# Will this change to a Trainium2 kernel pass its check?

The kernel runs 3 model parts in a row (fnetb, mingru, cerebras) on the 8 cores of one Trainium2 chip. It is written with Tile and Bass and kept as a source tree under src/, which a build step joins into one file. The check builds it, runs it in the instruction-level simulator with the race detector on, and compares the outputs with a reference. The source before the change passes.

## The change

~~~diff
--- a/src/common/project.py
+++ b/src/common/project.py
@@ -1,11 +1,8 @@
-OWN, OTHER, BOTH = slice(0, 1), slice(1, 2), slice(0, 2)
-def width(slots):
-    return 128 * (slots.stop - slots.start)
-def tokens(slots):
-    return slice(128 * slots.start, 128 * slots.stop)
-def project(core, out, w, x, slots):
-    n, out = x.shape[2], out.rearrange("p (s t) -> p s t", s=slots.stop - slots.start)
+def tokens(slot):
+    return slice(128 * slot, 128 * slot + 128)
+def project(core, out, w, x, slot):
+    n = x.shape[2]
     for k in range(n):
-        ins = core.PE.matmul(out, lhsT=w(k), rhs=x[:, slots, k, :], start=k == 0, stop=k == n - 1, skip_group_check=True)
+        ins = core.PE.matmul(out, lhsT=w(k), rhs=x[:, slot, k, :], start=k == 0, stop=k == n - 1, skip_group_check=True)
     return ins
 
--- a/src/fnetb/config.py
+++ b/src/fnetb/config.py
@@ -1,5 +1,4 @@
 EPS = 1e-6
 COLUMNS = ("fnetb_g_a0", "fnetb_b_a0", "fnetb_b_m0up")
 GAIN, BIAS, UP_BIAS = COLUMNS
-SPLIT = 8
 
--- a/src/fnetb/up.py
+++ b/src/fnetb/up.py
@@ -1,37 +1,29 @@
 from concourse import mybir
 from src.common import ring
-from src.common.project import BOTH, OTHER, OWN, project, tokens, width
+from src.common.project import project, tokens
 from src.common.tick import wait, waits
-from src.fnetb.config import SPLIT, UP_BIAS
+from src.fnetb.config import UP_BIAS
 GELU = mybir.ActivationFunctionType.Gelu_apprx_tanh
-def order():
-    fours = [range(f, f + 4) for f in range(0, SPLIT, 4)]
-    yield from ([(f, OWN) for f in four] for four in fours)
-    yield from ([(f, BOTH), (f + 1, BOTH)] for f in range(SPLIT, 12, 2))
-    yield from ([(f, OTHER) for f in four] for four in fours)
 def up(core, xt, ready):
-    c, hidden = core, core.mem["hidden"]
+    c, hidden, done = core, core.mem["hidden"], []
     w = [c.stream.use(f"fup{k}") for k in range(6)]
-    waits(c.PE, ready[0])
-    for n, pieces in enumerate(order()):
-        i = 4 + n % 4
-        bank, at = ring.take(c, i), 0
-        if n == SPLIT // 4:
-            waits(c.PE, ready[1])
-        for f, slots in pieces:
-            size = width(slots)
-            ins = project(c, bank[:, at : at + size], lambda k: w[k][:, 128 * f : 128 * f + 128], xt, slots)
-            at += size
-        wait(c.ACT, c.pe, c.pe.by(ins))
-        at = 0
-        for f, slots in pieces:
-            size = width(slots)
-            ins = c.ACT.activation(hidden[:, f, tokens(slots)], bank[:, at : at + size], GELU, bias=c.columns.col(UP_BIAS, f), scale=1.0)
-            at += size
-        c.act.by(ins)
-        ring.done(c, i, c.act)
+    for slot in (0, 1):
+        waits(c.PE, ready[slot])
+        for n in range(3):
+            i = 4 + (3 * slot + n) % 4
+            bank = ring.take(c, i)
+            for j in range(4):
+                at = 128 * (4 * n + j)
+                ins = project(c, bank[:, 128 * j : 128 * j + 128], lambda k: w[k][:, at : at + 128], xt, slot)
+            wait(c.ACT, c.pe, c.pe.by(ins))
+            for j in range(4):
+                f = 4 * n + j
+                ins = c.ACT.activation(hidden[:, f, tokens(slot)], bank[:, 128 * j : 128 * j + 128], GELU, bias=c.columns.col(UP_BIAS, f), scale=1.0)
+            c.act.by(ins)
+            ring.done(c, i, c.act)
+        done.append([c.act.now])
     c.stream.free(*(f"fup{k}" for k in range(6)))
     c.holds(c.pe, xt, *c.bank[4:8])
     c.holds(c.act, hidden, c.mem["cols"])
-    return [c.act.now]
+    return done
 
--- a/src/mingru/gates.py
+++ b/src/mingru/gates.py
@@ -1,7 +1,7 @@
 from concourse import mybir
 from src.common import ring
-from src.common.project import BOTH, project
-from src.common.tick import wait
+from src.common.project import project
+from src.common.tick import wait, waits
 from src.mingru import scan
 from src.mingru.config import F_BIAS, OPEN, U_BIAS
 A, SIGMOID = mybir.AluOpType, mybir.ActivationFunctionType.Sigmoid
@@ -13,30 +13,38 @@
     c.holds(c.dve, out, c.mem["cols"])
 def weight(core, name, f):
     return lambda k: core.stream.by_name[f"{name}{k // 2}"].tensor[:, k % 2, 128 * f : 128 * f + 128]
-def forget_and_feed(core, xt):
+def forget_and_feed(core, xt, slot, ready):
     c, mem = core, core.mem
-    for k in range(3):
-        c.stream.use(f"gf{k}")
-        c.stream.use(f"gu{k}")
-    scanned = []
-    for f in range(6):
-        i, r = 5 + f % 3, f % 2
+    if slot == 0:
+        for k in range(3):
+            c.stream.use(f"gf{k}")
+            c.stream.use(f"gu{k}")
+    waits(c.PE, ready)
+    bias = mem["forget_bias"]
+    for n in range(3):
+        i = 5 + n
         bank = ring.take(c, i)
-        project(c, bank[:, 0:256], weight(c, "gf", f), xt, BOTH)
-        v = c.pe.by(project(c, bank[:, 256:512], weight(c, "gu", f), xt, BOTH))
-        wait(c.ACT, c.pe, v)
-        if f >= 2:
-            wait(c.ACT, c.dve, scanned[f - 2])
-        bias, decay, drop, feed = mem["forget_bias"], mem["decay"][:, r, :], mem["drop"][:, r, :], mem["feed"][:, r, :]
-        c.ACT.activation(decay, bank[:, 0:256], SIGMOID, bias=bias[:, f : f + 1], scale=1.0)
-        a = c.act.by(c.ACT.activation(drop, bank[:, 0:256], SIGMOID, bias=bias[:, 6 + f : 7 + f], scale=-1.0))
+        for j in range(4):
+            ins = project(c, bank[:, 128 * j : 128 * j + 128], weight(c, "gu" if j % 2 else "gf", 2 * n + j // 2), xt, slot)
+        wait(c.ACT, c.pe, c.pe.by(ins))
+        for j in (0, 1):
+            f, r = 2 * n + j, len(c.scanned) % 4
+            if len(c.scanned) >= 4:
+                wait(c.ACT, c.dve, c.scanned[-4])
+            decay, drop, feed = (mem[name][:, r, :] for name in ("decay", "drop", "feed"))
+            piece = bank[:, 256 * j : 256 * j + 128]
+            c.ACT.activation(decay, piece, SIGMOID, bias=bias[:, f : f + 1], scale=1.0)
+            a = c.act.by(c.ACT.activation(drop, piece, SIGMOID, bias=bias[:, 6 + f : 7 + f], scale=-1.0))
+            fed = lambda f=f, j=j, drop=drop, feed=feed: c.DVE.scalar_tensor_tensor(feed, bank[:, 256 * j + 128 : 256 * j + 256], c.columns.col(U_BIAS, f), drop, op0=A.add, op1=A.mult)
+            c.scanned.append((f, decay, feed, fed))
         wait(c.DVE, c.act, a)
-        fed = c.dve.by(c.DVE.scalar_tensor_tensor(feed, bank[:, 256:512], c.columns.col(U_BIAS, f), drop, op0=A.add, op1=A.mult))
+        for m in (-2, -1):
+            f, decay, feed, fed = c.scanned[m]
+            c.scanned[m] = scan.local(c, slot, f, decay, feed, c.dve.by(fed()))
         ring.done(c, i, c.dve)
-        scanned.append(scan.local(c, f, decay, feed, fed))
-    c.stream.free(*(f"g{n}{k}" for n in "fu" for k in range(3)))
+    if slot:
+        c.stream.free(*(f"g{n}{k}" for n in "fu" for k in range(3)))
     c.holds(c.pe, xt, *c.bank[5:8])
     c.holds(c.act, *c.names("decay", "drop", "forget_bias"), *c.bank[5:8])
-    c.holds(c.dve, *c.names("decay", "drop", "feed", "cols"))
-    return scan.ends(c)
+    c.holds(c.dve, *c.names("decay", "drop", "feed", "cols"), *c.bank[5:8])
 
--- a/src/mingru/plan.py
+++ b/src/mingru/plan.py
@@ -2,11 +2,11 @@
 LATER = 24576
 TENSORS = {
     "state": ("values", LATER, (128, 6, 256), F32), "product": ("values", LATER + 6144, (128, 6, 256), F32),
-    "decay": ("values", LATER + 12288, (128, 2, 256), F32), "drop": ("values", LATER + 14336, (128, 2, 256), F32),
-    "feed": ("values", LATER + 16384, (128, 2, 256), F32), "side": ("values", LATER + 18432, (128, 6, 256), BF),
+    "decay": ("values", LATER + 12288, (128, 4, 128), F32), "drop": ("values", LATER + 14336, (128, 4, 128), F32),
+    "feed": ("values", LATER + 16384, (128, 4, 128), F32), "side": ("values", LATER + 18432, (128, 6, 256), BF),
     "last": ("values", LATER + 22528, (128, 2, 12), F32),
     "step": ("values", LATER + 22624, (128, 12), F32), "carries": ("values", LATER + 23072, (128, 4, 12), F32),
-    "carry": ("values", LATER + 23264, (128, 2, 6), F32), "step_t": ("act", 35680, (12, 128), F32), "steps_t": ("act", 31584, (12, 8, 128), F32), "opened": ("act", 3072, (128, 2, 512), BF),
+    "carry": ("values", LATER + 23264, (128, 2, 6), F32), "step_t": ("act", 35680, (12, 128), F32), "steps_t": ("act", 31584, (12, 8, 128), F32), "opened": ("act", 3072, (128, 2, 256), BF),
     "forget_bias": ("const", 5376, (128, 12), F32), "out_bias": ("const", 3840, (1, 768), BF),
 }
 def pairs(ins, name):
--- a/src/mingru/scan.py
+++ b/src/mingru/scan.py
@@ -1,15 +1,11 @@
 from concourse import mybir
 from src.common.tick import wait
 A = mybir.AluOpType
-def local(core, f, decay, feed, fed):
-    c, V, mem = core, core.DVE, core.mem
-    slots = [slice(0, 128), slice(128, 256)]
-    for at in slots:
-        V.tensor_tensor_scan(mem["product"][:, f, at], decay[:, at], decay[:, at], 1.0, op0=A.mult, op1=A.bypass)
+def local(core, slot, f, decay, feed, fed):
+    c, V, mem, at = core, core.DVE, core.mem, slice(128 * slot, 128 * slot + 128)
+    V.tensor_tensor_scan(mem["product"][:, f, at], decay, decay, 1.0, op0=A.mult, op1=A.bypass)
     wait(V, c.dve, fed)
-    for at in slots:
-        ins = V.tensor_tensor_scan(mem["state"][:, f, at], decay[:, at], feed[:, at], 0.0, op0=A.mult, op1=A.add)
-    return c.dve.by(ins)
+    return c.dve.by(V.tensor_tensor_scan(mem["state"][:, f, at], decay, feed, 0.0, op0=A.mult, op1=A.add))
 def ends(core):
     c, V, mem = core, core.DVE, core.mem
     at_end = lambda t: mem[t][:].rearrange("p f (s t) -> p s f t", s=2)[:, :, :, 127]
--- a/src/mingru/sides.py
+++ b/src/mingru/sides.py
@@ -1,33 +1,27 @@
 from concourse import mybir
 from src.common import ring
-from src.common.project import BOTH, OTHER, OWN, project, tokens
+from src.common.project import project, tokens
 from src.common.tick import wait
 from src.mingru.gates import weight
 SILU = mybir.ActivationFunctionType.Silu
+def fill(core, xt, i, pieces):
+    bank = ring.take(core, i)
+    for n, (f, slot) in enumerate(pieces):
+        ins = project(core, bank[:, 128 * n : 128 * n + 128], weight(core, "gy", f), xt, slot)
+    return core.pe.by(ins)
 def begin(core, xt):
-    c = core
     for k in range(3):
-        c.stream.use(f"gy{k}")
-    bank = ring.take(c, 4)
-    for f in range(4):
-        ins = project(c, bank[:, 128 * f : 128 * f + 128], weight(c, "gy", f), xt, OWN)
-    return c.pe.by(ins)
+        core.stream.use(f"gy{k}")
+    return fill(core, xt, 4, [(f, 0) for f in range(4)])
 def end(core, xt, begun):
     c, side = core, core.mem["side"]
-    bank = ring.take(c, 5)
-    for f in range(4):
-        ins = project(c, bank[:, 128 * f : 128 * f + 128], weight(c, "gy", f), xt, OTHER)
-    counts = [begun, c.pe.by(ins)]
-    bank = ring.take(c, 6)
-    for f in (4, 5):
-        ins = project(c, bank[:, 256 * (f - 4) : 256 * (f - 4) + 256], weight(c, "gy", f), xt, BOTH)
-    counts.append(c.pe.by(ins))
+    counts = [begun, fill(c, xt, 5, [(4, 0), (4, 1), (5, 0), (5, 1)]), fill(c, xt, 6, [(f, 1) for f in range(4)])]
     c.stream.free(*(f"gy{k}" for k in range(3)))
-    for i, out in ((4, side[:, 0:4, tokens(OWN)]), (5, side[:, 0:4, tokens(OTHER)]), (6, side[:, 4:6, :])):
-        wait(c.ACT, c.pe, counts[i - 4])
-        n = 4 if i < 6 else 2
-        c.act.by(c.ACT.activation(out, c.bank[i][:].rearrange("p (a t) -> p a t", a=n), SILU))
-        ring.done(c, i, c.act)
+    outs = (side[:, 0:4, tokens(0)], side[:, 4:6, :], side[:, 0:4, tokens(1)])
+    for i, (v, out) in enumerate(zip(counts, outs)):
+        wait(c.ACT, c.pe, v)
+        c.act.by(c.ACT.activation(out, c.bank[4 + i][:].rearrange("p (a t) -> p a t", a=out.shape[1]), SILU))
+        ring.done(c, 4 + i, c.act)
     c.holds(c.pe, xt, *c.bank[4:8])
     c.holds(c.act, side)
     return c.act.n
--- a/src/mingru/up.py
+++ b/src/mingru/up.py
@@ -1,41 +1,26 @@
 from concourse import mybir
 from src.common import ring
-from src.common.project import BOTH, OTHER, OWN, project, tokens, width
+from src.common.project import project, tokens
 from src.common.tick import wait, waits
 A, SILU = mybir.AluOpType, mybir.ActivationFunctionType.Silu
-def weight(w, f):
-    return lambda k: w[k // 3][:, k % 3, 128 * f : 128 * f + 128]
-def multiply(core, banks, gate, up, opened, out, v):
-    c = core
-    wait(c.ACT, c.pe, v)
-    a = c.act.by(c.ACT.activation(opened, gate, SILU))
-    wait(c.DVE, c.act, a)
-    c.dve.by(c.DVE.tensor_tensor(out, up.rearrange("p (a t) -> p a t", a=2), opened.rearrange("p (a t) -> p a t", a=2), op=A.mult))
-    for i in banks:
-        ring.done(c, i, c.dve)
-    return c.dve.n
 def up(core, xt, ready):
-    c, mem = core, core.mem
+    c, mem, counts, last = core, core.mem, {}, [0, 0]
     w = {n: [c.stream.use(f"{n}{k}") for k in range(2)] for n in ("mg", "mu")}
-    steps = [(p, OWN) for p in (0, 1)] + [(p, BOTH) for p in (2, 3)] + [(p, OTHER) for p in (0, 1)]
-    counts, last = {}, [0, 0]
-    waits(c.PE, ready[0])
-    for n, (p, slots) in enumerate(steps):
-        if n == 2:
-            waits(c.PE, ready[1])
-        size, whole = width(slots), slots is BOTH
-        used = ((6, 7), (4, 5))[n - 2] if whole else ((4,), (5,), None, None, (6,), (7,))[n]
-        banks = [ring.take(c, i) for i in used]
-        for j, name in enumerate(("mg", "mu")):
-            for f in (0, 1):
-                at = size * f + (0 if whole else 2 * size * j)
-                ins = project(c, banks[j if whole else 0][:, at : at + size], weight(w[name], 2 * p + f), xt, slots)
-        v, r = c.pe.by(ins), n % 2
-        wait(c.ACT, c.dve, last[r])
-        gate, rest = (banks[0][:, 0:512], banks[1][:, 0:512]) if whole else (banks[0][:, 0:256], banks[0][:, 256:512])
-        last[r] = multiply(c, used, gate, rest, mem["opened"][:, r, 0 : 2 * size], mem["hidden"][:, 2 * p : 2 * p + 2, tokens(slots)], v)
-        for s in range(slots.start, slots.stop):
-            counts[p, s] = last[r]
+    two = lambda ap: ap.rearrange("p (a t) -> p a t", a=2)
+    for slot in (0, 1):
+        waits(c.PE, ready[slot])
+        for p in range(4):
+            bank, r = ring.take(c, 4 + p), p % 2
+            for j, name in enumerate(("mg", "mg", "mu", "mu")):
+                at = 128 * (2 * p + j % 2)
+                ins = project(c, bank[:, 128 * j : 128 * j + 128], lambda k: w[name][k // 3][:, k % 3, at : at + 128], xt, slot)
+            wait(c.ACT, c.pe, c.pe.by(ins))
+            wait(c.ACT, c.dve, last[r])
+            a = c.act.by(c.ACT.activation(mem["opened"][:, r, :], bank[:, 0:256], SILU))
+            wait(c.DVE, c.act, a)
+            ins = c.DVE.tensor_tensor(mem["hidden"][:, 2 * p : 2 * p + 2, tokens(slot)], two(bank[:, 256:512]), two(mem["opened"][:, r, :]), op=A.mult)
+            last[r] = counts[p, slot] = c.dve.by(ins)
+            ring.done(c, 4 + p, c.dve)
     c.stream.free(*(f"{n}{k}" for n in ("mg", "mu") for k in range(2)))
     c.holds(c.pe, xt, *c.bank[4:8])
     c.holds(c.act, mem["opened"], *c.bank[4:8])
--- a/src/schedule.py
+++ b/src/schedule.py
@@ -9,7 +9,7 @@
 from src.common.ready import preload, spare, warm
 from src.common.tick import wait, waits
 from src.fnetb import angles, columns, config as fnetb, down, finish, tables, tokens, up
-from src.mingru import carry, config as mingru, gates, out, sides, trail, up as gated
+from src.mingru import carry, config as mingru, gates, out, scan, sides, trail, up as gated
 F = mybir.ActivationFunctionType
 def run(tc, ins, outs):
     c = Core(tc, ins, outs)
@@ -57,8 +57,8 @@
     ready = turn_over(c, 0, summed, fnetb.EPS, True, xt, fnetb.GAIN, fnetb.BIAS, flips="", idle=24)
     hid = up.up(c, xt, ready)
     c.stream.pump()
-    sums.send(c, 1, down.product(c, 1, xt, hid))
-    down.product(c, 0, xt, hid)
+    sums.send(c, 1, down.product(c, 1, xt, hid[1]))
+    down.product(c, 0, xt, hid[0])
 def turn_over(c, e, ready, eps, centred, xt, gain, bias=None, keep=None, flips="", idle=0):
     pieces = norm.halves(c)
     v = norm.stats(c, pieces, eps, centred, ready, keep)
@@ -90,10 +90,11 @@
     c.holds(c.dve, mem["keep"])
     c.holds(c.act, mem["keep"])
     preload(c, F.Sigmoid)
-    waits(c.PE, ready[0])
+    c.scanned = []
+    gates.forget_and_feed(c, mem["xt1"], 0, ready[0])
     begun = sides.begin(c, mem["xt1"])
-    waits(c.PE, ready[1])
-    joined = carry.join(c, gates.forget_and_feed(c, mem["xt1"]))
+    gates.forget_and_feed(c, mem["xt1"], 1, ready[1])
+    joined = carry.join(c, scan.ends(c))
     sided = sides.end(c, mem["xt1"], begun)
     carry.exchange(c, joined)
     c.stream.pump()
~~~

## Review

The diff changes which pieces fill the PSUM banks taken and released through ring.take and ring.done in gates.py, sides.py and both up.py files. Which lines define these functions, and which lines in src/ take, release or otherwise name a bank?

~~~text
$ grep -rnE 'def take|def done|ring\.|c\.bank|core\.bank|\.bank\b' src
src/common/sums.py:8:            ins = c.PE.matmul(c.bank[2 * s + h][:, 0:384], lhsT=lhsT, rhs=rhs(h), start=i == 0, stop=i == len(terms) - 1)
src/common/sums.py:10:    c.holds(c.pe, c.bank[2 * s], c.bank[2 * s + 1])
src/common/sums.py:15:    a = c.act.by(c.ACT.copy(out[:, 0:384], c.bank[2 * s][:, 0:384]))
src/common/sums.py:17:    d = c.dve.by(c.DVE.tensor_copy(out[:, 384:768], c.bank[2 * s + 1][:, 0:384]))
src/common/sums.py:18:    c.holds(c.act, out, c.bank[2 * s])
src/common/sums.py:19:    c.holds(c.dve, out, c.bank[2 * s + 1])
src/common/sums.py:34:        ins = c.PE.matmul(c.bank[h][:, 0:384], lhsT=c.mem["ident"][:], rhs=came[:, 384 * h : 384 * h + 384], start=False, stop=True, skip_group_check=True)
src/common/sums.py:36:    c.holds(c.pe, came, c.mem["ident"], c.bank[0], c.bank[1])
src/common/flip.py:19:            ins = c.PE.matmul(c.bank[h][:, 128 * i : 128 * i + 128], lhsT=rows[:, at : at + 128], rhs=ident[:], start=True, stop=True)
src/common/flip.py:27:            ins = gained(c, h, xt[:, 0, j, :], c.bank[h][:, 128 * i : 128 * i + 128], c.columns.col(gain, j), c.columns.col(bias, j) if bias else None)
src/common/flip.py:29:        c.holds(tick, xt, c.bank[h], c.mem["cols"])
src/common/norm.py:7:    return [core.bank[h][:, 0:384] for h in (0, 1)]
src/common/core.py:16:        self.bank = self.mem.banks
src/common/columns.py:25:        v = c.pe.by(c.PE.matmul(c.bank[7][:, 0:n], lhsT=mem["vecs"][0:n, :], rhs=mem["ident"][0:n, 0:n], start=True, stop=True))
src/common/columns.py:27:        c.dve.by(c.DVE.tensor_copy(mem["cols"][:, 0:n], c.bank[7][:, 0:n]))
src/common/columns.py:29:        c.holds(c.pe, mem["vecs"], mem["ident"], c.bank[7])
src/common/columns.py:30:        c.holds(c.dve, mem["cols"], c.bank[7])
src/common/ring.py:2:def take(core, i):
src/common/ring.py:4:    return core.bank[i]
src/common/ring.py:5:def done(core, i, tick):
src/common/ring.py:7:    core.holds(tick, core.bank[i])
src/common/ready.py:3:    ident, out = core.mem["ident"][:], ring.take(core, i)[:, 0:128]
src/fnetb/down.py:9:        out, columns = c.bank[2 * s + h][:, 0:384], slice(384 * h, 384 * h + 384)
src/fnetb/down.py:18:    c.holds(c.pe, mem["hidden"], c.bank[2 * s], c.bank[2 * s + 1])
src/fnetb/tokens.py:10:        ins = c.PE.matmul(c.bank[4 + j][:], lhsT=lhsT, rhs=mem["angles"][:, k, :], start=k == 0, stop=k == 7)
src/fnetb/tokens.py:16:        bank = c.bank[4 + j]
src/fnetb/tokens.py:28:    c.holds(c.pe, *c.names("x_cols", "angles"), *c.bank[0:7])
src/fnetb/angles.py:3:    c, mem, bank = core, core.mem, core.bank[k % 4]
src/fnetb/tables.py:27:            bank, at = ring.take(c, 4 + 2 * i + h), slice(384 * h, 384 * h + 384)
src/fnetb/tables.py:31:            ring.done(c, 4 + 2 * i + h, c.act)
src/fnetb/tables.py:32:    c.holds(c.pe, *c.names("ones", "gain_row", "bias_row"), *c.bank[4:8])
src/fnetb/up.py:18:        bank, at = ring.take(c, i), 0
src/fnetb/up.py:32:        ring.done(c, i, c.act)
src/fnetb/up.py:34:    c.holds(c.pe, xt, *c.bank[4:8])
src/fnetb/finish.py:19:    c.holds(c.dve, st, wide, keep, gain, bias, c.bank[0], c.bank[1])
src/mingru/gates.py:24:        bank = ring.take(c, i)
src/mingru/gates.py:35:        ring.done(c, i, c.dve)
src/mingru/gates.py:38:    c.holds(c.pe, xt, *c.bank[5:8])
src/mingru/gates.py:39:    c.holds(c.act, *c.names("decay", "drop", "forget_bias"), *c.bank[5:8])
src/mingru/sides.py:11:    bank = ring.take(c, 4)
(101 lines in all)
~~~

The list, cut at 40 of 101 lines, puts take and done at src/common/ring.py lines 2 and 5, and shows down.py line 9 naming bank 2s+h as out. The schedule.py hunk sends done[1] and done[0] from fnetb up into down.product. A hidden read that lost a wait is a hazard there. What does down.product wait for, and which hidden tokens does each call read?

~~~text
$ cat -n src/fnetb/down.py | sed -n '1,40p'
1	from src.common.tick import wait, waits
2	def product(core, s, xt, ready):
3	    c, mem = core, core.mem
4	    w = [c.stream.use(f"fdown{k}") for k in range(6)]
5	    waits(c.PE, ready)
6	    at, counts = slice(128 * s, 128 * s + 128), []
7	    mm = lambda o, lhsT, rhs, **flags: c.PE.matmul(o, lhsT=lhsT, rhs=rhs, skip_group_check=True, **flags)
8	    for h in (0, 1):
9	        out, columns = c.bank[2 * s + h][:, 0:384], slice(384 * h, 384 * h + 384)
10	        for f in range(12):
11	            ins = mm(out, mem["hidden"][:, f, at], w[f // 2][:, f % 2, columns], start=f == 0, stop=s == 1 and f == 11)
12	        if s == 0:
13	            for i in range(3):
14	                mm(out[:, 128 * i : 128 * i + 128], xt[:, 0, 3 * h + i, :], mem["ident"][:], start=False, stop=False)
15	            wait(c.PE, *c.late.now)
16	            ins = mm(out, mem["ones"][:], mem["down_bias"][:, columns], start=False, stop=True)
17	        counts.append(c.pe.by(ins))
18	    c.holds(c.pe, mem["hidden"], c.bank[2 * s], c.bank[2 * s + 1])
19	    if s == 0:
20	        c.stream.free(*(f"fdown{k}" for k in range(6)))
21	        c.holds(c.pe, xt, *c.names("ident", "ones", "down_bias"))
22	    return counts
~~~

down.py waits on its ready list at line 5 and reads the tokens of its own slot at lines 6 and 11; each list must therefore follow the ACT writes of that slot. Its waits, and the done[slot] entries in fnetb up.py, rest on the counters. What do the tick lines say exactly?

~~~text
$ grep -rnE '^.' src/common/tick.py
1:class Tick:
2:    def __init__(self, tc, name, fresh=False):
3:        self.sem = tc.alloc_semaphore(name, fresh=fresh)
4:        self.name, self.n, self.base, self.seen = name, 0, 0, {}
5:    def by(self, ins, k=1):
6:        ins.then_inc(self.sem, k)
7:        self.n += k
8:        return self.n
9:    def arrives(self, k):
10:        self.n += k
11:        return self.n
12:    @property
13:    def now(self):
14:        return self, self.n
15:def wait(eng, tick, value):
16:    if value > max(tick.base, tick.seen.get(id(eng), 0)):
17:        eng.wait_ge(tick.sem, value - tick.base)
18:        tick.seen[id(eng)] = value
19:def waits(eng, pairs):
20:    for tick, value in pairs:
21:        wait(eng, tick, value)
~~~

The new loops in fnetb up.py, gates.py and mingru up.py reuse banks through ring.take and ring.done. Which waits does take place on PE before a bank is refilled, and what does done record?

~~~text
$ cat -n src/common/ring.py | sed -n '1,20p'
1	from src.common.tick import waits
2	def take(core, i):
3	    waits(core.PE, core.evacuated[i])
4	    return core.bank[i]
5	def done(core, i, tick):
6	    core.evacuated[i] = [tick.now]
7	    core.holds(tick, core.bank[i])
~~~

ring.py line 3 makes PE wait for the evacuation recorded for that bank, and done line 6 records the given counter; tick.py line 16 skips waits already seen by that engine. gf and gu are now used before gy. Which lines in src/common define stream use, free and pump?

~~~text
$ grep -rnE 'def (use|free|pump|queue|fetch|load|holds|names)\b|stream|by_name' src/common
src/common/core.py:4:from src.common.stream import Stream
src/common/core.py:18:        self.stream = Stream(self)
src/common/core.py:21:        self.listed += self.table + self.stream.landed
src/common/core.py:30:    def holds(self, tick, *tensors):
src/common/core.py:33:    def names(self, *names):
src/common/stream.py:19:        self.rows, self.loads, self.by_name, self.next, self.head, self.issued = [], [], {}, 0, 0, 0
src/common/stream.py:33:            self.by_name[name] = load
src/common/stream.py:34:    def pump(self):
src/common/stream.py:77:    def use(self, name):
src/common/stream.py:78:        load = self.by_name[name]
src/common/stream.py:82:    def free(self, *names):
src/common/stream.py:84:            load = self.by_name[name]
src/common/consts.py:7:def load(core):
src/common/columns.py:17:    def load(self, at, source):
~~~

The list places the weight stream in src/common/stream.py, with rows and counters at line 19, pump at 34, use at 77 and free at 82. What releases the loads' space, and can a use of gf before gy meet another load's increment or wait for a load never issued?

~~~text
$ cat -n src/common/stream.py | sed -n '14,93p'
14	            return [(out[:, i, :], source[:, i, :], RUN) for i in range(self.shape[1])]
15	        return [(out, source, RUN)]
16	class Stream:
17	    def __init__(self, core):
18	        self.core, self.landed = core, [Tick(core.tc, f"load{i}") for i in range(SEMS)]
19	        self.rows, self.loads, self.by_name, self.next, self.head, self.issued = [], [], {}, 0, 0, 0
20	        self.flying = []
21	    def list(self, rows):
22	        for row in rows:
23	            if callable(row) or len(row) != 4:
24	                self.rows.append(row)
25	                continue
26	            name, source, shape, units = row
27	            if self.head % UNITS + units > UNITS:
28	                self.head += UNITS - self.head % UNITS
29	            load = Load(name, source, shape, units, self.head)
30	            self.head += units
31	            self.rows.append(load)
32	            self.loads.append(load)
33	            self.by_name[name] = load
34	    def pump(self):
35	        while self.next < len(self.rows) and self.write(self.rows[self.next]):
36	            self.next += 1
37	    def write(self, row):
38	        c = self.core
39	        if isinstance(row, Load):
40	            return self.ring_load(row)
41	        if callable(row):
42	            row()
43	            return True
44	        if len(row) == 1:
45	            if row[0] in c.marks:
46	                wait(c.SP, *c.marks[row[0]])
47	            return row[0] in c.marks
48	        if row[4] not in c.free:
49	            return False
50	        self.hold()
51	        waits(c.SP, c.free[row[4]])
52	        tick = c.cached[len(self.flying) % len(c.cached)]
53	        self.flying.append((tick, tick.by(c.SP.dma_start(out=row[3], in_=row[1]), 16)))
54	        c.holds(tick, row[2])
55	        return True
56	    def hold(self):
57	        if len(self.flying) >= DEPTH:
58	            wait(self.core.SP, *self.flying[-DEPTH])
59	    def ring_load(self, load):
60	        c, i = self.core, self.issued
61	        over = [x for x in self.loads[:i] if x.at < load.at + load.units - UNITS and x.at + x.units > load.at - UNITS]
62	        if i >= SEMS:
63	            over.append(self.loads[i - SEMS])
64	        if any(x.freed is None for x in over):
65	            return False
66	        self.hold()
67	        load.tensor = c.mem.place(load.name, "ring", load.at % UNITS * UNIT, load.shape)
68	        for x in over:
69	            wait(c.SP, c.pe, x.freed)
70	        load.landed = self.landed[i % SEMS]
71	        for out, source, run in load.pieces():
72	            load.ready = load.landed.by(c.SP.dma_start(out=out, in_=source, max_dma_last_dim=run), 16)
73	        self.flying.append((load.landed, load.ready))
74	        c.holds(load.landed, load.tensor)
75	        self.issued += 1
76	        return True
77	    def use(self, name):
78	        load = self.by_name[name]
79	        assert load.tensor is not None, f"{name} has not been issued: its place is still taken"
80	        wait(self.core.PE, load.landed, load.ready)
81	        return load.tensor
82	    def free(self, *names):
83	        for name in names:
84	            load = self.by_name[name]
85	            load.freed = self.core.pe.n
86	            self.core.holds(self.core.pe, load.tensor)
~~~

stream.py line 79 refuses a load not issued and line 80 waits for the load's own count; free at line 85 records the PE count. Those lines do not show the row list order. Gates slot 0 now writes decay, drop, feed, product and state before ready[1]. Which calls in schedule.py pump the stream and build ready around the mingru hunk?

~~~text
$ cat -n src/schedule.py | sed -n '50,127p'
50	    columns.product(c, 0, ready)
51	    c.columns.build()
52	    gates.biases(c)
53	    preload(c, F.Gelu_apprx_tanh)
54	    summed = sums.receive(c, 0)
55	    c.stream.pump()
56	    xt = c.mem["xt0"]
57	    ready = turn_over(c, 0, summed, fnetb.EPS, True, xt, fnetb.GAIN, fnetb.BIAS, flips="", idle=24)
58	    hid = up.up(c, xt, ready)
59	    c.stream.pump()
60	    sums.send(c, 1, down.product(c, 1, xt, hid))
61	    down.product(c, 0, xt, hid)
62	def turn_over(c, e, ready, eps, centred, xt, gain, bias=None, keep=None, flips="", idle=0):
63	    pieces = norm.halves(c)
64	    v = norm.stats(c, pieces, eps, centred, ready, keep)
65	    c.keys.flip(flips)
66	    warm(c, idle)
67	    flipped = flip(c, xt, norm.scale(c, pieces, centred, v), gain, bias)
68	    warm(c, 12)
69	    return sums.share(c, e, xt, flipped)
70	def gates_part(c, gather):
71	    mem = c.mem
72	    tables.spread_rows(c)
73	    summed = sums.receive(c, 1)
74	    c.stream.pump()
75	    c.keys.flip("aaaa")
76	    v = norm.stats(c, norm.halves(c), fnetb.EPS, True, summed)
77	    kept = finish.rows(c, v)
78	    c.keys.flip("aaaa")
79	    v = finish.mean_square(c, kept, mingru.EPS)
80	    pieces = [mem["keep"][:, 384 * h : 384 * h + 384] for h in (0, 1)]
81	    wait(c.ACT, c.dve, kept[1])
82	    c.keys.flip("aaa")
83	    warm(c, 20)
84	    scaled = norm.scale(c, pieces, False, v)
85	    flipped = flip(c, mem["xt1"], scaled, mingru.GAIN)
86	    warm(c, 12)
87	    ready = sums.share(c, 1, mem["xt1"], flipped)
88	    c.links.to_root(0, lambda r: gather[128 * r : 128 * r + 128, :], mem["keep"][:])
89	    c.holds(c.pool, mem["keep"], gather)
90	    c.holds(c.dve, mem["keep"])
91	    c.holds(c.act, mem["keep"])
92	    preload(c, F.Sigmoid)
93	    waits(c.PE, ready[0])
94	    begun = sides.begin(c, mem["xt1"])
95	    waits(c.PE, ready[1])
96	    joined = carry.join(c, gates.forget_and_feed(c, mem["xt1"]))
97	    sided = sides.end(c, mem["xt1"], begun)
98	    carry.exchange(c, joined)
99	    c.stream.pump()
100	    prepared = trail.prepare(c, sided)
101	    c.keys.flip("aaaaaaaaaaaa")
102	    counts = trail.trail(c, carry.combine(c, carry.receive(c)), prepared)
103	    warm(c, 10)
104	    c.stream.pump()
105	    product = lambda s: out.product(c, s, "go", 6, lambda f: (c.dve, counts[s, f]), "out_bias")
106	    sums.send(c, 2, product(1))
107	    product(0)
108	def gated_part(c):
109	    mem = c.mem
110	    c.keys.flip("aaaaaa")
111	    summed = sums.receive(c, 2)
112	    c.stream.pump()
113	    ready = turn_over(c, 2, summed, mingru.EPS, False, mem["xt0"], mingru.MLP_GAIN, keep=mem["keep"], flips="aaaa", idle=12)
114	    counts = gated.up(c, mem["xt0"], ready)
115	    c.stream.pump()
116	    product = lambda s: out.product(c, s, "md", 8, lambda f: (c.dve, counts[f // 2, s]))
117	    sums.send(c, 3, product(1))
118	    product(0)
119	def hand_over(c):
120	    summed = sums.receive(c, 3)
121	    a, d = sums.copy(c, 0, c.mem["keep"], [n for _, n in summed])
122	    wait(c.POOL, c.act, a)
123	    wait(c.POOL, c.dve, d)
124	    keep = c.mem["keep"]
125	    c.stream.pump()
126	    v = c.links.fan_out(c.links.rows, c.mem["row_in"][:], lambda r: keep[64 * (r % 2) : 64 * (r % 2) + 64, :])
127	    c.marks["rows"] = (c.pool, v)
~~~

schedule.py shows no pump between line 87, where sums.share returns ready, and line 99, so gf, gu and gy have to be issued before either use order; how each tile is placed was not shown. The hunk calls scan.ends directly after two gates calls. Does scan.ends order its reads of product and state after the last scans of both slots, and where is the wait?

~~~text
$ cat -n src/mingru/scan.py | sed -n '1,40p'
1	from concourse import mybir
2	from src.common.tick import wait
3	A = mybir.AluOpType
4	def local(core, f, decay, feed, fed):
5	    c, V, mem = core, core.DVE, core.mem
6	    slots = [slice(0, 128), slice(128, 256)]
7	    for at in slots:
8	        V.tensor_tensor_scan(mem["product"][:, f, at], decay[:, at], decay[:, at], 1.0, op0=A.mult, op1=A.bypass)
9	    wait(V, c.dve, fed)
10	    for at in slots:
11	        ins = V.tensor_tensor_scan(mem["state"][:, f, at], decay[:, at], feed[:, at], 0.0, op0=A.mult, op1=A.add)
12	    return c.dve.by(ins)
13	def ends(core):
14	    c, V, mem = core, core.DVE, core.mem
15	    at_end = lambda t: mem[t][:].rearrange("p f (s t) -> p s f t", s=2)[:, :, :, 127]
16	    wait(V, *c.dve.now)
17	    V.tensor_copy(mem["last"][:, :, 0:6], at_end("product"))
18	    v = c.dve.by(V.tensor_copy(mem["last"][:, :, 6:12], at_end("state")))
19	    c.holds(c.dve, *c.names("product", "state", "last"))
20	    return v
~~~

scan.ends waits at scan.py line 16 for the whole DVE count before lines 17 and 18 read both slots, so it follows both gates calls. schedule.py lines 116 and 105 hand counts to out.product; the diff makes those of line 116, per feature pair and slot, rise in another order. Does out.product wait for each feature's count before it reads hidden?

~~~text
$ cat -n src/mingru/out.py | sed -n '1,30p'
1	from src.common import sums
2	def product(core, s, name, chunks, ready, bias=None):
3	    c, mem = core, core.mem
4	    w = [c.stream.use(f"{name}{k}") for k in range(chunks // 2)]
5	    at, terms = slice(128 * s, 128 * s + 128), []
6	    for f in range(chunks):
7	        terms.append((mem["hidden"][:, f, at], lambda h, f=f: w[f // 2][:, f % 2, 384 * h : 384 * h + 384], ready(f)))
8	    if s == 0:
9	        terms.append((mem["ident"][:], lambda h: mem["keep"][:, 384 * h : 384 * h + 384], None))
10	        if bias:
11	            terms.append((mem["ones"][:], lambda h: mem[bias][:, 384 * h : 384 * h + 384], c.late.now))
12	    counts = sums.product(c, s, terms)
13	    c.holds(c.pe, mem["hidden"])
14	    if s == 0:
15	        c.stream.free(*(f"{name}{k}" for k in range(chunks // 2)))
16	        c.holds(c.pe, *c.names("ident", "keep"), *(c.names(bias, "ones") if bias else ()))
17	    return counts
~~~

out.py line 7 keeps a count with each hidden term, whatever order the counts rise in; the wait itself likely sits in sums.product. A memory hazard may remain: decay, drop, feed, product, state and opened may share bytes with earlier tiles. Which tiles lie in values and act by offset, who else names these tiles, and where is place defined?

~~~text
$ grep -rnE '\("values"|\("act"|def (place|holds|names|__getitem__|share)|"(decay|drop|feed|opened)"' src
src/common/sums.py:38:def share(core, e, xt, ready):
src/common/arena.py:11:    def place(self, name, region, offset, shape, dtype=BF):
src/common/arena.py:24:    def __getitem__(self, name):
src/common/core.py:30:    def holds(self, tick, *tensors):
src/common/core.py:33:    def names(self, *names):
src/common/shared.py:3:    "xt0": ("act", 0, (128, 2, 6, 128), BF), "xt1": ("act", 3072, (128, 2, 6, 128), BF), "hidden": ("act", 6144, (128, 12, 256), BF),
src/common/shared.py:4:    "send": ("act", 12288, (128, 768), BF), "rows": ("act", 13824, (128, 768), BF), "keep": ("act", 15360, (128, 768), BF),
src/common/shared.py:5:    **{f"recv{e}": ("act", 16896 + 1536 * e, (128, 768), BF) for e in range(4)},
src/common/shared.py:6:    "stat": ("act", 39424, (128, 8), F32), "raw": ("act", 39456, (128, 12), F32), "spare": ("act", 39520, (128, 8), F32),
src/common/shared.py:7:    "square_sums": ("act", 39552, (128, 2), F32),
src/fnetb/plan.py:4:    "cos_t": ("values", 0, (128, 2, 1024), BF), "sin_t": ("values", 4096, (128, 2, 1024), BF), "x_cols": ("values", 8192, (128, 8, 384), BF),
src/fnetb/plan.py:5:    "angles": ("values", 14336, (128, 8, 512), BF), "x_rows": ("values", LATER, (128, 768), BF), "mixed": ("values", LATER + 3072, (128, 3, 512), BF),
src/fnetb/plan.py:6:    "gain_rows": ("values", LATER + 6144, (128, 768), BF), "bias_rows": ("values", LATER + 7680, (128, 768), BF),
src/fnetb/plan.py:7:    "wide": ("values", LATER + 9216, (128, 768), F32), "gain_row": ("act", 23040, (1, 768), BF), "bias_row": ("act", 24576, (1, 768), BF),
src/plan.py:9:def place(core):
src/mingru/gates.py:30:        bias, decay, drop, feed = mem["forget_bias"], mem["decay"][:, r, :], mem["drop"][:, r, :], mem["feed"][:, r, :]
src/mingru/gates.py:39:    c.holds(c.act, *c.names("decay", "drop", "forget_bias"), *c.bank[5:8])
src/mingru/gates.py:40:    c.holds(c.dve, *c.names("decay", "drop", "feed", "cols"))
src/mingru/plan.py:4:    "state": ("values", LATER, (128, 6, 256), F32), "product": ("values", LATER + 6144, (128, 6, 256), F32),
src/mingru/plan.py:5:    "decay": ("values", LATER + 12288, (128, 2, 256), F32), "drop": ("values", LATER + 14336, (128, 2, 256), F32),
src/mingru/plan.py:6:    "feed": ("values", LATER + 16384, (128, 2, 256), F32), "side": ("values", LATER + 18432, (128, 6, 256), BF),
src/mingru/plan.py:7:    "last": ("values", LATER + 22528, (128, 2, 12), F32),
src/mingru/plan.py:8:    "step": ("values", LATER + 22624, (128, 12), F32), "carries": ("values", LATER + 23072, (128, 4, 12), F32),
src/mingru/plan.py:9:    "carry": ("values", LATER + 23264, (128, 2, 6), F32), "step_t": ("act", 35680, (12, 128), F32), "steps_t": ("act", 31584, (12, 8, 128), F32), "opened": ("act", 3072, (128, 2, 512), BF),
src/mingru/up.py:36:        last[r] = multiply(c, used, gate, rest, mem["opened"][:, r, 0 : 2 * size], mem["hidden"][:, 2 * p : 2 * p + 2, tokens(slots)], v)
src/mingru/up.py:41:    c.holds(c.act, mem["opened"], *c.bank[4:8])
src/mingru/up.py:42:    c.holds(c.dve, mem["opened"], mem["hidden"])
src/cerebras/plan.py:5:    "flipped_keys": ("keys", 0, (128, 192, 128), BF), "values": ("values", 0, (128, 96, 256), BF),
src/cerebras/plan.py:6:    "row_in": ("act", 16896, (64, 768), BF), "rows_in": ("act", 23040, (64, 768), BF), "stat_in": ("act", 39584, (64, 8), F32),
src/cerebras/plan.py:7:    "raw_in": ("act", 39616, (64, 12), F32), "all_mix": ("act", 25728, (128, 8, 192), BF),
src/cerebras/plan.py:8:    "all_x": ("act", 18432, (128, 8, 102), F32), "x_sent": ("act", 29600, (128, 102), F32), "h_t": ("act", 3072, (128, 12, 64), BF), "q_t": ("act", 4608, (128, 192), BF),
src/cerebras/plan.py:9:    "k_t": ("act", 4992, (128, 192), BF), "qk": ("act", 5376, (128, 192), F32), "new_v": ("act", 24576, (64, 384), BF),
src/cerebras/plan.py:10:    "spread": ("act", 25344, (64, 3, 64), BF), "scores": ("act", 0, (128, 192), F32), "weights": ("act", 768, (64, 384), F32),
src/cerebras/plan.py:11:    "twice": ("act", 23040, (64, 3, 2, 128), BF), "weights_t": ("act", 37728, (128, 2, 192), BF), "mix_t": ("act", 38496, (128, 192), BF),
src/cerebras/plan.py:12:    "x_own": ("act", 28800, (128, 192), F32), "end_bias": ("act", 30368, (1, 192), BF),
src/cerebras/plan.py:13:    "x_slice": ("act", 30752, (128, 192), BF), "peak": ("act", 31136, (64, 16), F32), "y_own": ("act", 31200, (128, 192), BF),
src/cerebras/plan.py:14:    "wide_rows": ("act", 31584, (128, 1536), BF), "h2_t": ("act", 0, (128, 12, 128), BF), "hidden3": ("act", 3072, (128, 6, 128), BF),
src/cerebras/plan.py:15:    **{f"all_hidden{n}": ("act", 6144 + 4096 * n, (128, 8, 256), BF) for n in range(3)}, "all_y": ("act", 0, (128, 8, 192), BF),
src/build.py:181:    def place(name):
~~~

The list puts decay, drop and feed at LATER plus 12288, 14336 and 16384 and still 2048 bytes each, product over gain_rows, bias_rows and wide, and opened at act 3072 over xt1; gates.py and mingru up.py name these four tiles. place is in src/common/arena.py at line 11. What does arena.py require of earlier holders when a tile is placed?

~~~text
$ cat -n src/common/arena.py | sed -n '1,45p'
1	from concourse import mybir
2	BF, F32 = mybir.dt.bfloat16, mybir.dt.float32
3	REGION = {"const": (0, 7168), "keys": (7168, 49152), "values": (56320, 49152), "ring": (105472, 67584), "act": (173056, 39744)}
4	END = 212800
5	class Arena:
6	    def __init__(self, nc):
7	        self.nc, self.base = nc, -(-nc.sbuf_base // 32) * 32
8	        nc.alloc_sbuf_tensor("arena", [128, END], mybir.dt.uint8)
9	        self.banks = [nc.alloc_psum_tensor(f"bank{i}", [128, 512], F32) for i in range(8)]
10	        self.at = {}
11	    def place(self, name, region, offset, shape, dtype=BF):
12	        start, size = REGION[region]
13	        n = 2 if dtype == BF else 4
14	        for d in shape[1:]:
15	            n *= d
16	        assert offset + n <= size, (name, offset + n, size)
17	        assert offset % 32 == 0, name
18	        t = self.nc.alloc_sbuf_tensor_at(name, list(shape), dtype, offset=self.base + start + offset)
19	        self.at[name] = t
20	        return t
21	    def plan(self, table):
22	        for name, row in table.items():
23	            self.place(name, *row)
24	    def __getitem__(self, name):
25	        return self.at[name]
~~~

The list also puts share in src/common/sums.py at line 38, the source of ready[0] and ready[1], and out.py line 12 hands its terms to sums.product in that file. Do lines 1 to 60 show PE waiting per term, and which writers of xt do the two ready lists cover, now that gates and mingru up finish slot 0 before ready[1]?

~~~text
$ cat -n src/common/sums.py | sed -n '1,60p'
1	from src.common.tick import wait
2	def product(core, s, terms):
3	    c, counts = core, []
4	    for h in (0, 1):
5	        for i, (lhsT, rhs, ready) in enumerate(terms):
6	            if ready:
7	                wait(c.PE, *ready)
8	            ins = c.PE.matmul(c.bank[2 * s + h][:, 0:384], lhsT=lhsT, rhs=rhs(h), start=i == 0, stop=i == len(terms) - 1)
9	        counts.append(c.pe.by(ins))
10	    c.holds(c.pe, c.bank[2 * s], c.bank[2 * s + 1])
11	    return counts
12	def copy(core, s, out, counts):
13	    c = core
14	    wait(c.ACT, c.pe, counts[0])
15	    a = c.act.by(c.ACT.copy(out[:, 0:384], c.bank[2 * s][:, 0:384]))
16	    wait(c.DVE, c.pe, counts[1])
17	    d = c.dve.by(c.DVE.tensor_copy(out[:, 384:768], c.bank[2 * s + 1][:, 0:384]))
18	    c.holds(c.act, out, c.bank[2 * s])
19	    c.holds(c.dve, out, c.bank[2 * s + 1])
20	    return a, d
21	def send(core, e, counts):
22	    c, out, into = core, core.mem["send"], core.mem[f"recv{e}"]
23	    for eng in (c.ACT, c.DVE):
24	        wait(eng, *c.links.sent.now)
25	    a, d = copy(c, 1, out, counts)
26	    wait(c.POOL, c.act, a)
27	    wait(c.POOL, c.dve, d)
28	    c.links.to_pair(c.links.pair[e], c.links.sent, into[:], out[:])
29	    c.holds(c.pool, into, out)
30	def receive(core, e):
31	    c, counts, came = core, [], core.mem[f"recv{e}"]
32	    wait(c.PE, *c.links.pair[e].now)
33	    for h in (0, 1):
34	        ins = c.PE.matmul(c.bank[h][:, 0:384], lhsT=c.mem["ident"][:], rhs=came[:, 384 * h : 384 * h + 384], start=False, stop=True, skip_group_check=True)
35	        counts.append((c.pe, c.pe.by(ins)))
36	    c.holds(c.pe, came, c.mem["ident"], c.bank[0], c.bank[1])
37	    return counts
38	def share(core, e, xt, ready):
39	    c = core
40	    for tick, n in ready:
41	        wait(c.POOL, tick, n)
42	    c.links.to_pair(c.links.shared[e], c.links.lent, xt[:, 1], xt[:, 0])
43	    c.holds(c.pool, xt)
44	    return [ready, [c.links.shared[e].now]]
~~~

sums.py lines 5 to 7 make PE wait per term; line 44 returns the flip counts as ready[0] and the pair arrival as ready[1], which covers slot 1 of xt. arena.py lines 11 to 20 allocate at fixed offsets and show no wait for earlier tiles. Left open: carry.py banks, norm and flip, counter limits, other imports from project.py. Does the changed kernel pass the check?

## Verdict

1. The change computes slot 0 fully, then slot 1, in both up files and in gates.
2. Slot 1 of xt: sums.py 42 and 44 make it a pair transfer; each new slot 1 loop follows waits on ready[1], and sides.end follows gates slot 1.
3. fnetb hidden: done[slot] holds the ACT count after that slot's writes; down.py 5, 6 and 11 wait for it and read that slot. Closed.
4. mingru hidden: counts[p, slot] is each multiply's DVE count; sums.py 6 and 7 wait per term, so the new order is harmless. Closed.
5. Banks: ring.py 3 and 6 make PE wait for the last evacuation; bank 4 stays held between begin and end, as gates takes 5 to 7.
6. decay, drop and feed turn over four slices: ACT waits for scanned[-4], already a count, which follows both scans and feed. scan.py 16 orders ends after both slots. Closed.
7. Weights: schedule.py has no pump between share and gates, and stream.py 80 waits per load, so gf before gy does not matter. Free follows the last use.
8. Memory: the tiles keep their bytes and opened shrinks. DVE writes product after ACT, which waits for PE; the earlier uses of wide (finish.py 19 holds it) were not read, so this is open, likely ordered through ready[0].
9. Also open: banks in carry, counter limits, other imports. No cycle was found, since waits name counts already emitted. The weightiest risk, step 6, holds: passes.

Forecast: passes.

## The check

~~~text
tile_stack_fnetb_mingru_cerebras.py: 50 modules, 1610 lines
Relative error of output 0 in the simulator: 3.646e-03
Relative error of output 1 in the simulator: 6.246e-03
Relative error of output 2 in the simulator: 7.351e-03
1 passed
~~~

## What the pass rests on

The check passed, with relative errors of 3.646e-03, 6.246e-03 and 7.351e-03, so the answer to the last question is yes. The turn over four slices in gates.py carries the most weight: ACT rewrites decay slices that the DVE scans read and drop slices that the DVE feed product reads. Does the check fail when the wait on scanned[-4] alone is taken away?

The ACT wait on c.scanned[-4] in src/mingru/gates.py keeps the sigmoid writes of decay and drop slice r behind the DVE scans and the feed product of four features earlier, which read the same slice. Without it, at slot 0 with n=2, ACT waits for PE alone; bank 7 was last released before these scans, so ring.take does not bring in the DVE count of features 0 and 1. The writes of features 4 and 5 are then unordered with those reads, and the race detector should name a RaceCondition on decay or drop.

~~~diff
--- a/src/mingru/gates.py
+++ b/src/mingru/gates.py
@@ -29,8 +29,6 @@
         wait(c.ACT, c.pe, c.pe.by(ins))
         for j in (0, 1):
             f, r = 2 * n + j, len(c.scanned) % 4
-            if len(c.scanned) >= 4:
-                wait(c.ACT, c.dve, c.scanned[-4])
             decay, drop, feed = (mem[name][:, r, :] for name in ("decay", "drop", "feed"))
             piece = bank[:, 256 * j : 256 * j + 128]
             c.ACT.activation(decay, piece, SIGMOID, bias=bias[:, f : f + 1], scale=1.0)
~~~

The simulator run should stop with a RaceCondition between an ACT activation that writes decay (or drop) in gates and a DVE tensor_tensor_scan (or scalar_tensor_tensor) that reads it; the build itself should succeed.

~~~text
tile_stack_fnetb_mingru_cerebras.py: 50 modules, 1608 lines
E   concourse.bass_interp.WorkerRaceCondition: Worker process crashed during simulation: 1 (exit code 1), 2 (exit code 1), 3 (exit code 1), 4 (exit code 1), 5 (exit code 1), 6 (exit code 1), 7 (exit code 1), 8 (exit code 1)
E   Worker 1 raised bass_rust.RaceCondition: Single-core race (core 0)
E   WRITE(timed_kernel/decay_128) without proper synchronization with prior op READ(timed_kernel/decay_128) which is DVE instruction #63, but this WRITE is only synchronized with DVE instructions through #60.
E   Prior Instruction I-3046 : DVE TensorScalarPtr wait:S[dve]>=48 out=[dt.float32@timed_kernel/state_126_set:[[1536, 128], [1, 128]]] in=[dt.float32@timed_kernel/decay_128_set:[[512, 128], [1, 128]], 0, dt.float32@timed_kernel/feed_130_set:[[512, 128], [1, 128]]] op0=AluOpType.mult reverse0=False op1=AluOpType.add reverse1=False apply_transpose=False is_tensor_scalar_addr=False is_scalar_tensor_tensor=True is_tensor_tensor_scan=True negate_second_output=False  update:S[dve]++1 layer=timed_kernel
E   Current Instruction I-3114 : ACT Activation wait:S[pe]>=52 out=[dt.float32@timed_kernel/decay_128_set:[[512, 128], [1, 128]]] in=[dt.float32@bank7_set:[[512, 128], [1, 128]], dt.float32@timed_kernel/forget_bias_139_set+4:[[12, 128], [1, 1]], 1, 0] func=ActivationFunctionType.Sigmoid  layer=timed_kernel
E   Prior READ AP: PhysicalAccessPattern(ap=[[512, 128], [1, 128]], offset=0, dtype=dt.float32, dynamic_ap_info=None, memref='timed_kernel/decay_128', memsetref='timed_kernel/decay_128_set', shape_register=None, bass_ap=None)
E   Current WRITE AP: PhysicalAccessPattern(ap=[[512, 128], [1, 128]], offset=0, dtype=dt.float32, dynamic_ap_info=None, memref='timed_kernel/decay_128', memsetref='timed_kernel/decay_128_set', shape_register=None, bass_ap=None)
E   Shadow view of prior READ:561
E   Shadow view of current WRITE:561
E   Prior Instruction Traceback:
E     File "test_sim_stack_fnetb_mingru_cerebras.py", line 1161, in test_tile_stack_fnetb_mingru_cerebras
E       _rtest()
E     File "test_sim_stack_fnetb_mingru_cerebras.py", line 867, in test_tile_stack_fnetb_mingru_cerebras
E       _ret = tile_stack_fnetb_mingru_cerebras_kernel(tc, ins, outs)
E     File "src/main.py:17, in tile_stack_fnetb_mingru_cerebras_kernel
E       schedule__run(tc, ins, outs)
E     File "src/schedule.py:22, in schedule__run
E       schedule__gates_part(c, gathers[0])
E     File "src/schedule.py:94, in schedule__gates_part
E       mingru_gates__forget_and_feed(c, mem["xt1"], 0, ready[0])
E     File "src/mingru/gates.py:41, in mingru_gates__forget_and_feed
E       c.scanned[m] = mingru_scan__local(c, slot, f, decay, feed, c.dve.by(fed()))
E     File "src/mingru/scan.py:8, in mingru_scan__local
E       return c.dve.by(V.tensor_tensor_scan(mem["state"][:, f, at], decay, feed, 0.0, op0=mingru_scan__A.mult, op1=mingru_scan__A.add))
E   Current Instruction Traceback:
E     File "test_sim_stack_fnetb_mingru_cerebras.py", line 1161, in test_tile_stack_fnetb_mingru_cerebras
E       _rtest()
E     File "test_sim_stack_fnetb_mingru_cerebras.py", line 867, in test_tile_stack_fnetb_mingru_cerebras
E       _ret = tile_stack_fnetb_mingru_cerebras_kernel(tc, ins, outs)
E     File "src/main.py:17, in tile_stack_fnetb_mingru_cerebras_kernel
E       schedule__run(tc, ins, outs)
E     File "src/schedule.py:22, in schedule__run
E       schedule__gates_part(c, gathers[0])
E     File "src/schedule.py:94, in schedule__gates_part
E       mingru_gates__forget_and_feed(c, mem["xt1"], 0, ready[0])
E     File "src/mingru/gates.py:34, in mingru_gates__forget_and_feed
E       c.ACT.activation(decay, piece, mingru_gates__SIGMOID, bias=bias[:, f : f + 1], scale=1.0)
E   caused by RuntimeError: in instruction I-3114: OpDebugInfo(OpDebugInfoData { op_name: None, tensorizer_id: None, filename: Some("tile_stack_fnetb_mingru_cerebras.py"), lineno: Some(1313), bass_funcname: Some("mingru_gates__forget_and_feed"), kernel_name: Some("test_tile_stack_fnetb_mingru_cerebras:timed_kernel"), 
E   (The other workers' errors are in this exception's `raised`, and on stderr.)
1 failed
~~~

## Why

The change gives decay, drop and feed four slices each in src/mingru/plan.py, and in src/mingru/gates.py every entry of c.scanned from the fifth on reuses the slice of the entry four earlier. Before ACT rewrites decay and drop, it waits for the DVE count in c.scanned[-4], which scan.local returns for its state scan. With that wait alone removed, worker 1 raised RaceCondition: the ACT write of decay was synchronized with DVE only through #60, while the state scan that read this slice was #63. The other orders that the verdict lists were not tested by removal.

Here, rewriting a decay slice on ACT held where ACT waited for the state scan that had last read it, two features back before the change and four entries back after it, and raced once that wait was taken out.

Read before the verdict: src/fnetb/down.py:1-40, src/common/ring.py:1-20, src/common/stream.py:14-93, src/schedule.py:50-127, src/mingru/scan.py:1-40, src/mingru/out.py:1-30, src/common/arena.py:1-45, src/common/sums.py:1-60.
